# Will this change to a Trainium2 kernel pass its check?

The kernel runs 3 model parts in a row (internvit, dcn, santa) on the 8 cores of one Trainium2 chip. It is written with Tile and Bass and kept as a source tree under src/, which a build step joins into one file. The check builds it, runs it in the instruction-level simulator with the race detector on, and compares the outputs with a reference. The source before the change passes.

## The change

~~~diff
--- a/src/dcn/cross1.py
+++ b/src/dcn/cross1.py
@@ -1,6 +1,6 @@
 from src.dcn import config as cfg
 from src.dcn.cross0 import four, product
-from src.common.types import ACT, ALU, BF16, P
+from src.common.types import ACT, ALU, BF16, LOG_EXP, P
 def turn_rows(k, f, m, turn):
     nc = k.nc
     for i, t in enumerate((m.y0A, m.y0B)):
@@ -12,6 +12,7 @@
 def run(k, d, vm):
     nc, pp = k.nc, k.arena.pp
     with k.flows.section("dcn_cross1") as f:
+        nc.scalar.preload_act_table_set(LOG_EXP)
         w1, w2 = k.stream.view("c1"), k.stream.view("d23", 0)
         for i, h in enumerate("AB"):
             x1, x2, xp, st, h2, x1all, h1all = (getattr(d, n + h) for n in ("x1", "x2", "xp", "st", "h2", "x1all", "h1all"))
--- a/src/dcn/finish.py
+++ b/src/dcn/finish.py
@@ -1,5 +1,5 @@
 from src.dcn import config as cfg
-from src.common.types import ACT, ALU, BF16, LOG_EXP, P
+from src.common.types import ACT, ALU, BF16, P
 def normalize(k, f, d, h):
     nc = k.nc
     xp, stall, mv, rs = (getattr(d, n + h) for n in ("xp", "stall", "mv", "rs"))
@@ -21,17 +21,17 @@
     nc, pp = k.nc, k.arena.pp
     with k.flows.section("dcn_finish") as f:
         w3 = k.stream.view("d23", 1)
-        nc.scalar.preload_act_table_set(LOG_EXP)
-        ready = {h: normalize(k, f, d, h) for h in "AB"}
         out = {}
         for b in range(4):
             h, i = "AB"[b // 2], b % 2
+            if i == 0:
+                ready = normalize(k, f, d, h)
             h2all, xp = getattr(d, "h2all" + h), getattr(d, "xp" + h)
             bank = pp[b // 2][:, i, 0:256]
             for j in range(8):
                 ins = nc.tensor.matmul(bank, h2all[:, j, i * P : (i + 1) * P], w3[:, j, :], start=j == 0, stop=j == 7)
             z = f.pe.tick(ins)
-            f.dve.wait(z, ready[h])
+            f.dve.wait(z, ready)
             out[b] = f.dve.tick(nc.vector.tensor_add(d.y1[:, b, :], bank, xp[:, i, :]))
             if b < 3:
                 turn = pp[2 + b // 2][:, i, :].bitcast(BF16)[:, 0:256].rearrange("p (m q) -> p m q", m=2)
--- a/src/santa/up.py
+++ b/src/santa/up.py
@@ -9,6 +9,7 @@
     r = f.act.tick(nc.scalar.activation(s.rs[:], s.mv[:, :, 1], ACT.Ln, bias=c.eps5[:]))
     f.act.wait(r)
     r = f.act.tick(nc.scalar.activation(s.rs[:], s.rs[:], ACT.Exp, scale=-0.5))
+    nc.scalar.preload_act_table_set(GELU)
     f.pe.wait(m, r)
     for i in range(2):
         for b in range(3):
@@ -41,7 +42,6 @@
             mul(m, j)
     for j in range(12, 16):
         norm.block(j)
-    nc.scalar.preload_act_table_set(GELU)
     out = []
     for bank in range(4):
         for m in (2 * bank, 2 * bank + 1):
--- a/src/schedule.py
+++ b/src/schedule.py
@@ -74,10 +74,9 @@
         vmlp.total(k, m, "B")
         cross1.run(k, d, m)
         for h in "AB":
-            t, src = getattr(d, "h2all" + h), getattr(d, "h2" + h)
-            line.landed(line.gather(t[:], src[:], "R p c -> S p R c"), t[:])
-            t, src = getattr(d, "stall" + h), getattr(d, "st" + h)
-            line.landed(line.gather(t[:], src[:], "R p b c -> S p R b c"), t[:])
+            for n, pattern in (("stall", "R p b c -> S p R b c"), ("h2all", "R p c -> S p R c")):
+                t, src = getattr(d, n + h), getattr(d, n[:2] + h)
+                line.landed(line.gather(t[:], src[:], pattern), t[:])
         line.to_first(s.every0[:], m.y0r[:])
         finish.run(k, d)
         line.landed(line.gather(s.st3all[:], d.st3[:], "R p b c -> S p R b c"), s.st3all[:])
~~~

## Review

The change moves two activation table loads, normalizes half B before block 2, and swaps the gather order of h2all and stall. What does src/dcn/finish.py contain, in particular the body of normalize and the waits that follow it?

~~~text
$ cat -n src/dcn/finish.py | sed -n '1,70p'
1	from src.dcn import config as cfg
2	from src.common.types import ACT, ALU, BF16, LOG_EXP, P
3	def normalize(k, f, d, h):
4	    nc = k.nc
5	    xp, stall, mv, rs = (getattr(d, n + h) for n in ("xp", "stall", "mv", "rs"))
6	    for b in range(2):
7	        ins = nc.vector.bn_aggr(mv[:, b, :], stall[:, :, b, :])
8	    m = f.dve.tick(ins)
9	    f.act.wait(m)
10	    m = f.act.tick(nc.scalar.activation(rs[:], mv[:, :, 1], ACT.Ln, bias=k.c.eps5[:]))
11	    f.act.wait(m)
12	    m = f.act.tick(nc.scalar.activation(rs[:], rs[:], ACT.Exp, scale=-0.5))
13	    f.dve.wait(m)
14	    for b in range(2):
15	        ins = nc.vector.tensor_scalar(xp[:, b, :], xp[:, b, :], mv[:, b, 0:1], rs[:, b : b + 1], ALU.subtract, ALU.mult)
16	    f.dve.wait(f.dve.tick(ins))
17	    wide = lambda t: t[:].unsqueeze(1).broadcast_to([P, 2, 256])
18	    f.dve.wait(f.dve.tick(nc.vector.tensor_mul(xp[:], xp[:], wide(d.gn))))
19	    return f.dve.tick(nc.vector.tensor_add(xp[:], xp[:], wide(d.bb)))
20	def run(k, d):
21	    nc, pp = k.nc, k.arena.pp
22	    with k.flows.section("dcn_finish") as f:
23	        w3 = k.stream.view("d23", 1)
24	        nc.scalar.preload_act_table_set(LOG_EXP)
25	        ready = {h: normalize(k, f, d, h) for h in "AB"}
26	        out = {}
27	        for b in range(4):
28	            h, i = "AB"[b // 2], b % 2
29	            h2all, xp = getattr(d, "h2all" + h), getattr(d, "xp" + h)
30	            bank = pp[b // 2][:, i, 0:256]
31	            for j in range(8):
32	                ins = nc.tensor.matmul(bank, h2all[:, j, i * P : (i + 1) * P], w3[:, j, :], start=j == 0, stop=j == 7)
33	            z = f.pe.tick(ins)
34	            f.dve.wait(z, ready[h])
35	            out[b] = f.dve.tick(nc.vector.tensor_add(d.y1[:, b, :], bank, xp[:, i, :]))
36	            if b < 3:
37	                turn = pp[2 + b // 2][:, i, :].bitcast(BF16)[:, 0:256].rearrange("p (m q) -> p m q", m=2)
38	                f.pe.wait(out[b])
39	                for m in range(2):
40	                    ins = nc.tensor.transpose(turn[:, m, :], d.y1[:, b, m * P : (m + 1) * P], k.c.ident[:])
41	                t = f.pe.tick(ins)
42	                f.dve.wait(out[b])
43	                sm = f.dve.tick(nc.vector.bn_stats(d.st3[:, b, :], d.y1[:, b, :]))
44	                f.act.wait(t)
45	                ym = f.act.tick(nc.scalar.copy(d.y1T[:, :, 64 * b : 64 * b + 64], turn[:, :, 1::2]))
46	        f.finish(sm, d.st3)
47	        f.finish(ym, d.y1T, pp[2], pp[3])
48	        f.finish(out[3], d.y1, pp[0], pp[1], d.gn, d.bb, k.c.eps5, *(getattr(d, n + h) for n in ("xp", "stall", "mv", "rs") for h in "AB"))
49	        f.finish(z, d.h2allA, d.h2allB, k.stream.slot("d23"), k.c.ident)
~~~

Lines 3 to 19 show normalize ticking bn_aggr on DVE, Ln and Exp on ACT, then four DVE steps; line 34 waits on its last tick. Hazards: a table load placed where another activation set is needed, the swapped gather order, and normalize B behind work of half A. What does src/schedule.py run around cross1, the gathers and finish?

~~~text
$ cat -n src/schedule.py | sed -n '1,80p'
1	from types import SimpleNamespace
2	from src.common import consts
3	from src.common.params import Pack
4	from src.common.types import BF16, P
5	from src.dcn import config as dcn
6	from src.dcn import cross0, cross1, finish, weights
7	from src.dcn import plan as dplan
8	from src.internvit import config as vit
9	from src.internvit import enter, half_b, ln1
10	from src.internvit import mlp as vmlp
11	from src.internvit import plan as vplan
12	from src.internvit.attend import Attend
13	from src.santa import config as santa
14	from src.santa import mlp as smlp
15	from src.santa import plan as splan
16	from src.santa.down import reduce
17	def setup(k):
18	    sem, ins = k.tc.alloc_semaphore, k.ins
19	    k.sems = SimpleNamespace(x=[sem(f"x{i}") for i in range(4)], own=[sem(f"own{i}") for i in range(2)], w=[sem(f"w{i}") for i in range(3)], early=sem("early"), late=sem("late"), tail=sem("tail"))
20	    consts.make(k)
21	    k.stream.plan(vit.loads(ins) + dcn.loads(ins) + santa.loads(ins))
22	    k.after_up = {1: "sd0", 3: "sd2"}
23	    place = k.arena.place
24	    v, m, d, s = place("vit", vplan.ENTER), place("mlp", vplan.MLP), place("dcn", dplan.PLACES), place("santa", splan.PLACES)
25	    vars(d).update(vars(place("dcn2", dplan.LATER)))
26	    k.early = Pack(k, vit.EARLY, v.pk0, v.cols0, v.cols0b)
27	    k.late = Pack(k, vit.LATE, v.pk1, v.cols1)
28	    k.tail = Pack(k, dcn.COLUMNS + santa.COLUMNS, d.pk2, d.cols2)
29	    over = k.arena.over_ring
30	    s.every0, s.every1, s.every2 = over("every0", [8, 1024], BF16, 10), over("every1", [8, 1024], BF16, 7), over("every2", [8, 512], BF16, 12)
31	    k.pid, k.spid = k.nc.vector.partition_id(), k.nc.sync.partition_id()
32	    return v, m, d, s
33	def store(k, s, i):
34	    o, every = k.outs[i], (s.every0, s.every1, s.every2)[i]
35	    rows = lambda out, in_: k.nc.sync.dma_start(out=out, in_=in_, cond=k.spid == 0)
36	    if i == 0:
37	        for half in range(2):
38	            rows(o.rearrange("(h r q) c -> h q r c", h=2, r=8)[half], every[64 * half : 64 * half + 64])
39	    elif i == 1:
40	        for b in range(4):
41	            rows(o.rearrange("(b p) (r c) -> b p r c", p=P, r=8)[b], every[:, :, 256 * b : 256 * b + 256])
42	    else:
43	        rows(o[0:P, :].rearrange("p (r c) -> p r c", r=8), every[:, :, 0:256])
44	        rows(o[P:192, :].rearrange("p (r c) -> p r c", r=8), every[0:64, :, 256:512])
45	def arrivals(v, m, d, s):
46	    return [v.mrall, v.gotA, v.gotB, *(getattr(m, n + h) for n in "hg" for h in "AB"), d.yT, d.x1allA, d.h1allA, d.x1allB, d.h1allB, d.stallA, d.stallB, d.h2allA, d.h2allB, s.st3all, s.yall, s.every0, s.every1, s.got0, s.got1, s.every2]
47	def pair(line, out, mine):
48	    line.landed(line.to_sibling(out, mine), out)
49	def run(k):
50	    v, m, d, s = setup(k)
51	    pp, tiles = k.arena.pp, arrivals(v, m, d, s)
52	    att = Attend(k, v, (pp[0], pp[3]), [pp[2][:, i, :] for i in range(2)], [pp[1][:, i, :] for i in range(2)])
53	    with k.x.line(len(tiles), [t[:] for t in tiles]) as line:
54	        ln1.statistics(k, v)
55	        line.landed(line.gather(v.mrall[:], v.mr[:], "R p c -> S p R c"), v.mrall[:])
56	        enter.run(k, v, att)
57	        line.landed(enter.to_owners(line, v.mixa, v.gotA), v.gotA[:])
58	        half_b.run(k, v, m, att)
59	        line.landed(enter.to_owners(line, v.mixb, v.gotB), v.gotB[:])
60	        pair(line, m.hA[:, 1], m.hA[:, 0])
61	        vmlp.first(k, v, m)
62	        pair(line, m.hB[:, 1], m.hB[:, 0])
63	        pair(line, m.gA[:], m.sA[:])
64	        vmlp.total(k, m, "A")
65	        line.landed(line.gather(d.yT[:], m.y0A[:], "R p k j -> S p R k j"), d.yT[:])
66	        vmlp.second_up(k, m, lambda f: weights.load_rows(k, f, d, (s.bd, santa.N + "b_down")), lambda f: weights.fold(k, f))
67	        cross0.run(k, d)
68	        for h in "AB":
69	            for n in ("x1", "h1"):
70	                t, src = getattr(d, f"{n}all{h}"), getattr(d, ("x1h" if n == "x1" else n) + h)
71	                line.landed(line.gather(t[:], src[:], "R p m c -> S p R m c"), t[:])
72	        vmlp.second_down(k, m)
73	        pair(line, m.gB[:], m.sB[:])
74	        vmlp.total(k, m, "B")
75	        cross1.run(k, d, m)
76	        for h in "AB":
77	            t, src = getattr(d, "h2all" + h), getattr(d, "h2" + h)
78	            line.landed(line.gather(t[:], src[:], "R p c -> S p R c"), t[:])
79	            t, src = getattr(d, "stall" + h), getattr(d, "st" + h)
80	            line.landed(line.gather(t[:], src[:], "R p b c -> S p R b c"), t[:])
~~~

The gathers at lines 76 to 80 run per half, h2all then stall. A remaining hazard is a fast core writing stallA into memory a slow core still uses. src/schedule.py names src/dcn/plan.py as the source of PLACES and LATER. At which offsets does that plan put the tiles of finish and of the gathers?

~~~text
$ cat -n src/dcn/plan.py | sed -n '1,70p'
1	from src.common.types import BF16, F32
2	PLACES = {
3	    "yT": ([8, 8, 64], BF16, 0),
4	    "x1allA": ([8, 2, 256], BF16, 8192),
5	    "x1allB": ([8, 2, 256], BF16, 16384),
6	    "h1allA": ([8, 2, 256], BF16, 24576),
7	    "h1allB": ([8, 2, 256], BF16, 32768),
8	    "x1hA": ([2, 256], BF16, 49152),
9	    "own": ([8, 2, 64], BF16, 55296),
10	    "x1A": ([2, 256], F32, 57344),
11	    "x1B": ([2, 256], F32, 63488),
12	    "x1hB": ([2, 256], BF16, 65536),
13	    "h1A": ([2, 256], BF16, 66560),
14	    "gn": ([256], BF16, 69632),
15	    "bn": ([256], BF16, 70144),
16	    "bd3": ([256], BF16, 70656),
17	    "bb": ([256], F32, 71168),
18	    "pk2": ([128], BF16, 72192),
19	    "cols2": ([47], F32, 72448),
20	    "stallA": ([8, 2, 6], F32, 76512),
21	    "stallB": ([8, 2, 6], F32, 76896),
22	    "st3": ([3, 6], F32, 77280),
23	    "stA": ([2, 6], F32, 77376),
24	    "stB": ([2, 6], F32, 77440),
25	    "mvA": ([2, 2], F32, 77504),
26	    "mvB": ([2, 2], F32, 77536),
27	    "rsA": ([2], F32, 77568),
28	    "rsB": ([2], F32, 77600),
29	    "bc0": ([2], F32, 77728),
30	    "h1B": ([2, 256], BF16, 77824),
31	    "h2allA": ([8, 256], BF16, 79872),
32	    "h2allB": ([8, 256], BF16, 83968),
33	}
34	LATER = {
35	    "x2A": ([2, 256], F32, 0),
36	    "x2B": ([2, 256], F32, 2048),
37	    "xpA": ([2, 256], F32, 4096),
38	    "xpB": ([2, 256], F32, 6144),
39	    "h2A": ([256], BF16, 45056),
40	    "h2B": ([256], BF16, 45568),
41	    "y1": ([4, 256], BF16, 47104),
42	    "y1T": ([2, 192], BF16, 49152),
43	}
~~~

The change moves the LOG_EXP load to the head of cross1, whose body has not been printed. Which activation functions and which order of PE, ACT and DVE work does src/dcn/cross1.py contain?

~~~text
$ cat -n src/dcn/cross1.py | sed -n '1,60p'
1	from src.dcn import config as cfg
2	from src.dcn.cross0 import four, product
3	from src.common.types import ACT, ALU, BF16, P
4	def turn_rows(k, f, m, turn):
5	    nc = k.nc
6	    for i, t in enumerate((m.y0A, m.y0B)):
7	        for j in range(8):
8	            ins = nc.tensor.transpose(turn[64 * i : 64 * i + 64, j * P : (j + 1) * P], t[:, j, :], k.c.ident[:])
9	    t = f.pe.tick(ins)
10	    f.act.wait(t)
11	    f.finish(f.act.tick(nc.scalar.copy(m.y0r[:], turn)), m.y0r, m.y0A, m.y0B, k.arena.pp[3], k.c.ident)
12	def run(k, d, vm):
13	    nc, pp = k.nc, k.arena.pp
14	    with k.flows.section("dcn_cross1") as f:
15	        w1, w2 = k.stream.view("c1"), k.stream.view("d23", 0)
16	        for i, h in enumerate("AB"):
17	            x1, x2, xp, st, h2, x1all, h1all = (getattr(d, n + h) for n in ("x1", "x2", "xp", "st", "h2", "x1all", "h1all"))
18	            z1 = pp[0][:, i, :].rearrange("p (m q) -> p m q", m=2)
19	            z = product(k, f, z1, w1, lambda j: x1all[:, j // 2, j % 2, :], 16)
20	            f.finish(z, x1all)
21	            f.dve.wait(z)
22	            for m in range(2):
23	                t = f.dve.tick(nc.vector.scalar_tensor_tensor(four(x2[:, m, :]), four(z1[:, m, :]), k.tail.col(cfg.N + "b_c1", m), d.own[:, 4 * i : 4 * i + 4, m, :], ALU.add, ALU.mult))
24	            f.dve.wait(t)
25	            xm = f.dve.tick(nc.vector.tensor_add(x2[:], x2[:], x1[:]))
26	            z2 = pp[1][:, i, 0:256]
27	            for j in range(16):
28	                ins = nc.tensor.matmul(z2, w2[:, j, :], h1all[:, j // 2, j % 2, :], start=j == 0, stop=j == 15)
29	            z = f.pe.tick(ins)
30	            f.finish(z, h1all)
31	            f.act.wait(z)
32	            hm = f.act.tick(nc.scalar.activation(h2[:], z2, ACT.Relu, bias=k.tail.col(cfg.N + "b_d2", 0)))
33	            f.finish(hm, h2)
34	            turn = pp[2][:, i, :].rearrange("p (b c) -> p b c", b=2)
35	            f.pe.wait(xm)
36	            for b in range(2):
37	                for m in range(2):
38	                    ins = nc.tensor.transpose(turn[:, b, m * P : (m + 1) * P], x2[:, m, b * P : (b + 1) * P], k.c.identf[:])
39	            tm = f.pe.tick(ins)
40	            f.dve.wait(tm)
41	            for b in range(2):
42	                ins = nc.vector.bn_stats(st[:, b, :], turn[:, b, :])
43	            sm = f.dve.tick(ins)
44	            f.finish(sm, st)
45	            f.act.wait(tm, sm)
46	            pm = f.act.tick(nc.scalar.copy(xp[:], turn))
47	            f.finish(pm, xp, x1, x2)
48	        turn_rows(k, f, vm, pp[3][:, 0, :].bitcast(BF16))
49	        f.finish(pm, pp[0], pp[1], pp[2], d.own, d.cols2)
50	        f.finish(tm, k.c.identf, k.stream.slot("c1"), k.stream.slot("d23"))
~~~

The activations after the moved LOG_EXP load in cross1 are Relu and copy in src/dcn/cross1.py lines 32 and 46 and 11. The change also moves the GELU load in src/santa/up.py ahead of the matmul loop, whose steps have not been printed. Every table load and each activation function in src matter now: where do they stand, and what do LOG_EXP and GELU name?

~~~text
$ grep -rnE 'preload_act_table_set|ACT\.|LOG_EXP|GELU|scalar\.(copy|mul|activation)' src
src/internvit/norm2.py:28:        self.xhm = f.act.tick(nc.scalar.copy(self.xh[:], self.x2[:]))
src/internvit/feed.py:20:            ins = nc.scalar.activation(self.m.hid[:, 4 * g + i, :], self.banks[g][:, i, :], ACT.Gelu_apprx_tanh, bias=self.k.late.col(cfg.N + "b_up", 4 * g + i))
src/internvit/mlp.py:4:from src.common.types import ALU, GELU, wide
src/internvit/mlp.py:21:        nc.scalar.preload_act_table_set(GELU)
src/internvit/attend.py:45:        self.exps[n] = f.act.tick(nc.scalar.activation(v.pT[:, n % RING, :], bank, ACT.Exp))
src/internvit/attend.py:60:            self.log = f.act.tick(nc.scalar.activation(rc, self.mixbanks[s % 2][z, :], ACT.Ln))
src/internvit/attend.py:63:            self.inverse = f.act.tick(nc.scalar.activation(rc, rc, ACT.Exp, scale=-1.0))
src/internvit/qkv.py:39:        a = f.act.tick(nc.scalar.activation(dst[0:64, 0, s], bank[0:64, :], ACT.Identity, bias=b0, scale=scale))
src/internvit/ln1.py:3:from src.common.types import ACT, ALU, LOG_EXP, P
src/internvit/ln1.py:9:        nc.scalar.preload_act_table_set(LOG_EXP)
src/internvit/ln1.py:29:        m = f.act.tick(nc.scalar.activation(v.mr[:, 1:2], v.mr[:, 1:2], ACT.Ln, bias=c.eps6[:]))
src/internvit/ln1.py:31:        m = f.act.tick(nc.scalar.activation(v.mr[:, 1:2], v.mr[:, 1:2], ACT.Exp, scale=-0.5))
src/internvit/ln1.py:58:        lane, copy = (f.dve, nc.vector.tensor_copy) if b in DVE_COPIES else (f.act, nc.scalar.copy)
src/dcn/cross0.py:29:                xm = f.act.tick(nc.scalar.copy(x1h[:, m, :], x1[:, m, :]))
src/dcn/cross0.py:34:                ins = nc.scalar.activation(h1[:, m, :], zd[:, m, :], ACT.Relu, bias=k.tail.col(cfg.N + "b_d1", m))
src/dcn/finish.py:2:from src.common.types import ACT, ALU, BF16, LOG_EXP, P
src/dcn/finish.py:10:    m = f.act.tick(nc.scalar.activation(rs[:], mv[:, :, 1], ACT.Ln, bias=k.c.eps5[:]))
src/dcn/finish.py:12:    m = f.act.tick(nc.scalar.activation(rs[:], rs[:], ACT.Exp, scale=-0.5))
src/dcn/finish.py:24:        nc.scalar.preload_act_table_set(LOG_EXP)
src/dcn/finish.py:45:                ym = f.act.tick(nc.scalar.copy(d.y1T[:, :, 64 * b : 64 * b + 64], turn[:, :, 1::2]))
src/dcn/cross1.py:11:    f.finish(f.act.tick(nc.scalar.copy(m.y0r[:], turn)), m.y0r, m.y0A, m.y0B, k.arena.pp[3], k.c.ident)
src/dcn/cross1.py:32:            hm = f.act.tick(nc.scalar.activation(h2[:], z2, ACT.Relu, bias=k.tail.col(cfg.N + "b_d2", 0)))
src/dcn/cross1.py:46:            pm = f.act.tick(nc.scalar.copy(xp[:], turn))
src/common/norm.py:14:    return cm, f.act.tick(nc.scalar.activation(sq[:], c[:], ACT.Square))
src/common/norm.py:18:    m = f.act.tick(nc.scalar.activation(rs[:], sums, ACT.Ln, bias=eps[:], scale=1.0 / width))
src/common/norm.py:20:    return f.act.tick(nc.scalar.activation(rs[:], rs[:], ACT.Exp, scale=-0.5))
src/common/types.py:6:LOG_EXP, GELU = "natural_log_exp_and_others", "gelu_apprx_tanh_and_others"
src/santa/down.py:16:        copy = nc.vector.tensor_copy if n % 2 == 0 else nc.scalar.copy
src/santa/up.py:2:from src.common.types import ACT, ALU, GELU, P
src/santa/up.py:9:    r = f.act.tick(nc.scalar.activation(s.rs[:], s.mv[:, :, 1], ACT.Ln, bias=c.eps5[:]))
src/santa/up.py:11:    r = f.act.tick(nc.scalar.activation(s.rs[:], s.rs[:], ACT.Exp, scale=-0.5))
src/santa/up.py:31:        self.h[j] = f.act.tick(nc.scalar.activation(s.h[:, j, :], t, ACT.Identity, bias=k.tail.col(cfg.N + "b_m", j), scale=k.tail.col(cfg.N + "g_m", j)))
src/santa/up.py:44:    nc.scalar.preload_act_table_set(GELU)
src/santa/up.py:53:            out.append(f.act.tick(nc.scalar.activation(s.hid[:, m, :], banks[bank][:, m % 2, 0:192], ACT.Gelu_apprx_tanh, bias=k.tail.col(cfg.N + "b_up", m))))
~~~

The offsets in src/dcn/plan.py are relative to a base that src/schedule.py takes from k.arena.place. Which file defines place and over_ring?

~~~text
$ grep -rnE 'def (place|over_ring|over)|class Arena|over_ring|BASE|def view|def slot' src
src/schedule.py:29:    over = k.arena.over_ring
src/common/arena.py:12:class Arena:
src/common/arena.py:21:    def over_ring(self, name, free, dtype, slot):
src/common/arena.py:25:    def place(self, layer, places, area=WORK_AT, limit=WORK_BYTES):
src/common/stream.py:11:    def slot(self, key):
src/common/stream.py:13:    def view(self, key, part=0):
src/build.py:181:    def place(name):
~~~

src/common/types.py line 6 names the two sets; Relu and copy now follow LOG_EXP in cross1, and Identity follows GELU in santa. Where do the libraries handle a table load and set membership?

~~~text
$ grep -rnE 'preload_act_table_set|natural_log_exp_and_others|gelu_apprx_tanh_and_others|act_table_set|ActTableLoad|LoadActFuncSet' lib/concourse
(library or docs, not printed)
~~~

The grep placed over_ring and place in src/common/arena.py at lines 21 and 25. Which addresses do the layers get there?

~~~text
$ cat -n src/common/arena.py | sed -n '1,60p'
1	from types import SimpleNamespace
2	from concourse import mybir
3	from src.common.types import BF16, F32, P
4	SLOTS, SLOT_BYTES = 15, 8192
5	CONST_BYTES = 1536
6	RING_AT = 0
7	CONST_AT = RING_AT + SLOTS * SLOT_BYTES
8	WORK_AT = CONST_AT + CONST_BYTES
9	WORK_BYTES = 86 * 1024
10	TOTAL = WORK_AT + WORK_BYTES
11	SIZE = {F32: 4, BF16: 2}
12	class Arena:
13	    def __init__(self, nc, stack):
14	        self.nc = nc
15	        base = -(-nc.sbuf_base // 32) * 32
16	        stack.enter_context(nc.sbuf_tensor("arena", [P, TOTAL + 32], mybir.dt.uint8))
17	        assert base + TOTAL <= nc.sbuf_usable_end
18	        self.base = base
19	        self.ring = [self._at(f"ring{i}", [SLOT_BYTES // 2], BF16, RING_AT + i * SLOT_BYTES) for i in range(SLOTS)]
20	        self.pp = [nc.alloc_psum_tensor(f"pp{i}", [P, 2, 512], F32) for i in range(4)]
21	    def over_ring(self, name, free, dtype, slot):
22	        return self._at(name, free, dtype, RING_AT + slot * SLOT_BYTES)
23	    def _at(self, name, free, dtype, offset):
24	        return self.nc.alloc_sbuf_tensor_at(name, [P, *free], dtype, offset=self.base + offset)
25	    def place(self, layer, places, area=WORK_AT, limit=WORK_BYTES):
26	        out = SimpleNamespace()
27	        for name, (free, dtype, offset) in places.items():
28	            size = SIZE[dtype]
29	            for n in free:
30	                size *= n
31	            assert offset % 32 == 0 and offset + size <= limit, (layer, name, offset, size)
32	            setattr(out, name, self._at(f"{layer}_{name}", free, dtype, area + offset))
33	        return out
~~~

The grep pointed to lib/concourse/act_sets.py lines 20, 52, 205 and 300 for table sets. What happens there when an activation's function is missing from the loaded set?

~~~text
$ cat -n lib/concourse/act_sets.py | sed -n '1,75p'
(library or docs, not printed)
~~~

The act_sets lines say that in a Bass kernel Bacc.insert_act_table_loads puts in a load where an instruction's function is missing from the set known to be loaded, so the activations after the moved loads stay served. src/common/arena.py lines 25 to 32 give layers the same base WORK_AT, so dcn offsets 76512 to 77280 of stallA and stallB can share bytes with vit tiles. Which tiles of src/internvit/plan.py cover those offsets?

~~~text
$ cat -n src/internvit/plan.py | sed -n '1,70p'
1	from src.common.types import BF16, F32
2	ENTER = {
3	    "xs": ([8, 1024], BF16, 0),
4	    "xn": ([3, 1024], BF16, 16384),
5	    "xnT": ([8, 1024], BF16, 22528),
6	    "xl": ([1024], BF16, 16384),
7	    "pT": ([4, 512], BF16, 0),
8	    "rc": ([2, 512], F32, 4096),
9	    "wraw": ([3, 8, 128], BF16, 38912),
10	    "ws": ([3, 8, 128], BF16, 45056),
11	    "qa": ([2, 1024], BF16, 51200),
12	    "ka": ([2, 1024], BF16, 55296),
13	    "va": ([2, 8, 128], BF16, 59392),
14	    "mixa": ([512], BF16, 63488),
15	    "mixb": ([512], BF16, 64512),
16	    "gotA": ([8, 64], BF16, 65536),
17	    "gotB": ([8, 64], BF16, 66560),
18	    "xo": ([1024], BF16, 67584),
19	    "xb": ([8, 128], F32, 69632),
20	    "pk0": ([128], BF16, 73728),
21	    "pk1": ([128], BF16, 73984),
22	    "cols0": ([18], F32, 74496),
23	    "cols0b": ([18], BF16, 74592),
24	    "cols1": ([80], F32, 74656),
25	    "vrow": ([128], BF16, 75168),
26	    "cqk": ([2], F32, 75424),
27	    "cqs": ([1], F32, 75456),
28	    "cv": ([128], F32, 75488),
29	    "st6": ([2, 6], F32, 76000),
30	    "mr": ([2], F32, 76064),
31	    "mrall": ([8, 2], F32, 76096),
32	    "mneg": ([2, 4, 72], BF16, 76512),
33	}
34	MLP = {
35	    "hA": ([2, 8, 64], BF16, 8192),
36	    "xhA": ([8, 64], BF16, 12288),
37	    "xhB": ([8, 64], BF16, 13312),
38	    "sqA": ([8, 64], BF16, 14336),
39	    "sqB": ([8, 64], BF16, 15360),
40	    "rsA": ([64], F32, 16384),
41	    "rsB": ([64], F32, 16640),
42	    "x2A": ([8, 64], F32, 40960),
43	    "cA": ([8, 64], F32, 43008),
44	    "x2B": ([8, 64], F32, 45056),
45	    "cB": ([8, 64], F32, 47104),
46	    "sA": ([8, 64], BF16, 49152),
47	    "sB": ([8, 64], BF16, 50176),
48	    "hid": ([16, 128], BF16, 51200),
49	    "y0A": ([8, 64], BF16, 59392),
50	    "y0B": ([8, 64], BF16, 60416),
51	    "y0r": ([1024], BF16, 61440),
52	    "hB": ([2, 8, 64], BF16, 67584),
53	    "ob": ([8], F32, 77664),
54	    "db": ([8], F32, 77696),
55	    "gA": ([8, 64], BF16, 77824),
56	    "gB": ([8, 64], BF16, 78848),
57	}
~~~

src/internvit/plan.py line 32 puts mneg over the stall bytes. The gathers of x1 and h1 at lines 68 to 71 of src/schedule.py carry the evidence that peers are past cross0. In src/dcn/cross0.py, which work precedes the h1 marks on a core, and which tiles are released?

~~~text
$ cat -n src/dcn/cross0.py | sed -n '1,50p'
1	import concourse.bass as bass
2	from src.dcn import config as cfg
3	from src.dcn import weights
4	from src.common.types import ACT, ALU, BF16, P
5	def product(k, f, bank, w, rhs, n):
6	    for m in range(2):
7	        for j in range(n):
8	            ins = k.nc.tensor.matmul(bank[:, m, :], w[:, j, m * P : (m + 1) * P], rhs(j), start=j == 0, stop=j == n - 1)
9	    return f.pe.tick(ins)
10	def four(ap):
11	    return ap.rearrange("p (r q) -> p r q", r=4)
12	def run(k, d):
13	    nc, pp = k.nc, k.arena.pp
14	    with k.flows.section("dcn_cross0") as f:
15	        const = weights.columns(k, f, d, pp[0][:, 0, :].bitcast(BF16))
16	        f.dve.wait(const)
17	        own = f.dve.tick(nc.vector.tensor_copy(d.own[:], d.yT[:, :, bass.ds((k.pid % 4) * 2, 2), :]))
18	        wc, wd = k.stream.view("c0"), k.stream.view("d1")
19	        marks = []
20	        for i, h in enumerate("AB"):
21	            x1, x1h, h1 = (getattr(d, n + h) for n in ("x1", "x1h", "h1"))
22	            zc, zd = (pp[j][:, i, :].rearrange("p (m q) -> p m q", m=2) for j in (2, 1))
23	            rhs = lambda j: d.yT[:, 4 * i : 4 * i + 4, j, :]
24	            z = product(k, f, zc, wc, rhs, 8)
25	            f.dve.wait(z, own)
26	            for m in range(2):
27	                ins = nc.vector.scalar_tensor_tensor(four(x1[:, m, :]), four(zc[:, m, :]), d.bc0[:, m : m + 1], d.own[:, 4 * i : 4 * i + 4, m, :], ALU.add, ALU.mult)
28	                f.act.wait(f.dve.tick(ins))
29	                xm = f.act.tick(nc.scalar.copy(x1h[:, m, :], x1[:, m, :]))
30	            f.finish(xm, x1, x1h)
31	            z = product(k, f, zd, wd, rhs, 8)
32	            f.act.wait(z, const)
33	            for m in range(2):
34	                ins = nc.scalar.activation(h1[:, m, :], zd[:, m, :], ACT.Relu, bias=k.tail.col(cfg.N + "b_d1", m))
35	            hm = f.act.tick(ins)
36	            f.finish(hm, h1)
37	        f.finish(hm, pp[0], pp[1], pp[2], d.own, d.bc0, d.bb, d.bn, d.bd3, d.pk2, d.cols2, k.c.ident)
38	        f.finish(z, d.yT, k.stream.slot("c0"), k.stream.slot("d1"))
~~~

The mneg tile spans 76512 plus 2 times 4 times 72 times 2 bytes, to 77664, over stallA, stallB and the tiles up to rsB. Which lines in src access mneg, and on which engine?

~~~text
$ grep -rnE mneg src
src/internvit/plan.py:32:    "mneg": ([2, 4, 72], BF16, 76512),
src/internvit/enter.py:50:        f.finish(last, pp[1], v.qa, v.ka, v.va, v.pT, v.xs, v.xn, v.xnT, v.wraw, v.ws, v.vrow, v.cqk, v.cqs, v.cv, v.mrall, v.mneg, v.cols0, v.cols0b, v.cols1, v.pk0, v.pk1, k.c.ident, k.c.ones)
src/internvit/attend.py:23:        self.free[u] = f.dve.tick(nc.vector.tensor_reduce(v.mneg[:, s % 2, qb, 64:65], buf[:], AX.XY, ALU.max, negate=True))
src/internvit/attend.py:29:        buf = self.maxbufs[u][:, 0, :].bitcast(v.mneg.dtype)
src/internvit/attend.py:32:            ins = nc.tensor.transpose(buf[0:72, qb * P : (qb + 1) * P], v.mneg[:, s % 2, qb, :], self.k.c.ident[:])
src/internvit/ln1.py:38:    nc.vector.memset(v.mneg[:], 0.0)
src/internvit/ln1.py:39:    f.finish(f.dve.tick(nc.vector.memset(v.qa[64:128, :, :], 0.0)), v.qa, v.mneg)
~~~

mneg was last seen in attention code. Does the changed kernel pass the check?

## Verdict

1. The change moves two table loads earlier, normalizes half B before block 2 and gathers stall before h2all.
2. Tables: Relu and copy follow LOG_EXP, Identity follows GELU. By act_sets.py lines 19 to 22, Bacc.insert_act_table_loads adds a missing load in a Bass kernel. Closed.
3. Early stall write: stallA and stallB (76512 to 77280) share bytes with mneg (76512 to 77664). Before, the stallA send followed the h2A send, which waits for hm. Now it follows sm, which follows tm; those transposes stand on PE after the h1allA matmuls (cross1.py lines 27 to 45). Peers' h1A comes after their attention work in traced order, so the evidence is likely equal. This risk weighs most.
4. Engine order: the waits written in normalize B name DVE and ACT ticks, and its bn_aggr also needs the gathered stallB; ACT work ahead of it waits for PE blocks 0 and 1, which need no half B result. No cycle.
5. Missing waits: ready is renewed at i == 0, before the reads of xp in both blocks; out[3] follows normalize B, so the release at finish.py line 48 stays true.
6. Still open: scheduler order, likely harmless.

Forecast: passes.

## The check

~~~text
tile_stack_internvit_dcn_santa.py: 32 modules, 1251 lines
Relative error of output 0 in the simulator: 2.823e-03
Relative error of output 1 in the simulator: 4.413e-03
Relative error of output 2 in the simulator: 5.022e-03
1 passed
~~~

## What the pass rests on

The check passed with output errors of 2.823e-03, 4.413e-03 and 5.022e-03. The wait on ready is the candidate guard of the new loop. Which exact lines of src/dcn/finish.py now hold normalize of each half and the wait before tensor_add?

~~~text
$ cat -n src/dcn/finish.py | sed -n '1,49p'
1	from src.dcn import config as cfg
2	from src.common.types import ACT, ALU, BF16, P
3	def normalize(k, f, d, h):
4	    nc = k.nc
5	    xp, stall, mv, rs = (getattr(d, n + h) for n in ("xp", "stall", "mv", "rs"))
6	    for b in range(2):
7	        ins = nc.vector.bn_aggr(mv[:, b, :], stall[:, :, b, :])
8	    m = f.dve.tick(ins)
9	    f.act.wait(m)
10	    m = f.act.tick(nc.scalar.activation(rs[:], mv[:, :, 1], ACT.Ln, bias=k.c.eps5[:]))
11	    f.act.wait(m)
12	    m = f.act.tick(nc.scalar.activation(rs[:], rs[:], ACT.Exp, scale=-0.5))
13	    f.dve.wait(m)
14	    for b in range(2):
15	        ins = nc.vector.tensor_scalar(xp[:, b, :], xp[:, b, :], mv[:, b, 0:1], rs[:, b : b + 1], ALU.subtract, ALU.mult)
16	    f.dve.wait(f.dve.tick(ins))
17	    wide = lambda t: t[:].unsqueeze(1).broadcast_to([P, 2, 256])
18	    f.dve.wait(f.dve.tick(nc.vector.tensor_mul(xp[:], xp[:], wide(d.gn))))
19	    return f.dve.tick(nc.vector.tensor_add(xp[:], xp[:], wide(d.bb)))
20	def run(k, d):
21	    nc, pp = k.nc, k.arena.pp
22	    with k.flows.section("dcn_finish") as f:
23	        w3 = k.stream.view("d23", 1)
24	        out = {}
25	        for b in range(4):
26	            h, i = "AB"[b // 2], b % 2
27	            if i == 0:
28	                ready = normalize(k, f, d, h)
29	            h2all, xp = getattr(d, "h2all" + h), getattr(d, "xp" + h)
30	            bank = pp[b // 2][:, i, 0:256]
31	            for j in range(8):
32	                ins = nc.tensor.matmul(bank, h2all[:, j, i * P : (i + 1) * P], w3[:, j, :], start=j == 0, stop=j == 7)
33	            z = f.pe.tick(ins)
34	            f.dve.wait(z, ready)
35	            out[b] = f.dve.tick(nc.vector.tensor_add(d.y1[:, b, :], bank, xp[:, i, :]))
36	            if b < 3:
37	                turn = pp[2 + b // 2][:, i, :].bitcast(BF16)[:, 0:256].rearrange("p (m q) -> p m q", m=2)
38	                f.pe.wait(out[b])
39	                for m in range(2):
40	                    ins = nc.tensor.transpose(turn[:, m, :], d.y1[:, b, m * P : (m + 1) * P], k.c.ident[:])
41	                t = f.pe.tick(ins)
42	                f.dve.wait(out[b])
43	                sm = f.dve.tick(nc.vector.bn_stats(d.st3[:, b, :], d.y1[:, b, :]))
44	                f.act.wait(t)
45	                ym = f.act.tick(nc.scalar.copy(d.y1T[:, :, 64 * b : 64 * b + 64], turn[:, :, 1::2]))
46	        f.finish(sm, d.st3)
47	        f.finish(ym, d.y1T, pp[2], pp[3])
48	        f.finish(out[3], d.y1, pp[0], pp[1], d.gn, d.bb, k.c.eps5, *(getattr(d, n + h) for n in ("xp", "stall", "mv", "rs") for h in "AB"))
49	        f.finish(z, d.h2allA, d.h2allB, k.stream.slot("d23"), k.c.ident)
~~~

Since src/dcn/finish.py lines 16 to 18 make DVE wait on its own ticks, same-engine order seems to need a semaphore. Which lines of docs say whether the race detector reports two DVE instructions with no wait between them?

~~~text
$ grep -rnE '([Rr]ace detector|RaceCondition).*(engine|in order|pipelin)|same.engine.*(race|wait|RAW)|(race|RAW).*same.engine' docs
(library or docs, not printed)
~~~

Line 34 is the place where the changed loop uses ready, renewed at line 28 for each half; the grep in docs did not show whether the race detector reports unordered DVE pairs. Does removing ready from that wait leave line 35 unordered with line 19 in the check's result?

In src/dcn/finish.py, ready is the DVE mark of the last tensor_add on xp (line 19), and line 34 waits for it before line 35 reads xp. The change renews ready per half, so the wait must follow normalize of half B in the middle of the loop. Without it, line 34 waits for PE alone, and the matmuls of blocks 0 and 2 do not read xp. The read at line 35 is then unordered with the write at line 19 on the same engine, which should likely be reported as a data race.

~~~diff
--- a/src/dcn/finish.py
+++ b/src/dcn/finish.py
@@ -31,7 +31,7 @@
             for j in range(8):
                 ins = nc.tensor.matmul(bank, h2all[:, j, i * P : (i + 1) * P], w3[:, j, :], start=j == 0, stop=j == 7)
             z = f.pe.tick(ins)
-            f.dve.wait(z, ready)
+            f.dve.wait(z)
             out[b] = f.dve.tick(nc.vector.tensor_add(d.y1[:, b, :], bank, xp[:, i, :]))
             if b < 3:
                 turn = pp[2 + b // 2][:, i, :].bitcast(BF16)[:, 0:256].rearrange("p (m q) -> p m q", m=2)
~~~

The build should succeed and the run should stop with a RaceCondition on the DVE, between the write of xpA at line 19 and its read at line 35, likely in block 0.

~~~text
tile_stack_internvit_dcn_santa.py: 32 modules, 1251 lines
E   concourse.bass_interp.WorkerRaceCondition: Worker process crashed during simulation: 1 (exit code 1), 4 (exit code 1), 5 (exit code 1), 7 (exit code 1), 8 (exit code 1)
E   Worker 1 raised bass_rust.RaceCondition: Single-core race (core 0)
E   READ(timed_kernel/dcn2_xpA_226) without proper synchronization with prior op WRITE(timed_kernel/dcn2_xpA_226) which is DVE instruction #112, but this READ is only synchronized with DVE instructions through #111.
E   Prior Instruction I-2727 : DVE TensorTensor wait:S[dve2]>=49 out=[dt.float32@timed_kernel/dcn2_xpA_226_set:[[512, 128], [1, 512]]] in=[dt.float32@timed_kernel/dcn2_xpA_226_set:[[512, 128], [1, 512]], dt.float32@timed_kernel/dcn_bb_194_set:[[256, 128], [0, 2], [1, 256]]] op=AluOpType.add  update:S[dve2]++1 layer=timed_kernel
E   Current Instruction I-2737 : DVE TensorTensor wait:S[pool0]>=3 out=[dt.bfloat16@timed_kernel/dcn2_y1_230_set:[[1024, 128], [1, 256]]] in=[dt.float32@pp0_set:[[1024, 128], [1, 256]], dt.float32@timed_kernel/dcn2_xpA_226_set:[[512, 128], [1, 256]]] op=AluOpType.add  update:S[dve2]++1 layer=timed_kernel
E   Prior WRITE AP: PhysicalAccessPattern(ap=[[512, 128], [1, 512]], offset=0, dtype=dt.float32, dynamic_ap_info=None, memref='timed_kernel/dcn2_xpA_226', memsetref='timed_kernel/dcn2_xpA_226_set', shape_register=None, bass_ap=None)
E   Current READ AP: PhysicalAccessPattern(ap=[[512, 128], [1, 256]], offset=0, dtype=dt.float32, dynamic_ap_info=None, memref='timed_kernel/dcn2_xpA_226', memsetref='timed_kernel/dcn2_xpA_226_set', shape_register=None, bass_ap=None)
E   Shadow view of prior WRITE:1199
E   Shadow view of current READ:1321
E   Prior Instruction Traceback:
E     File "test_sim_stack_internvit_dcn_santa.py", line 1161, in test_tile_stack_internvit_dcn_santa
E       _rtest()
E     File "test_sim_stack_internvit_dcn_santa.py", line 867, in test_tile_stack_internvit_dcn_santa
E       _ret = tile_stack_internvit_dcn_santa_kernel(tc, ins, outs)
E     File "src/main.py:23, in tile_stack_internvit_dcn_santa_kernel
E       schedule__run(k)
E     File "src/schedule.py:81, in schedule__run
E       dcn_finish__run(k, d)
E     File "src/dcn/finish.py:28, in dcn_finish__run
E       ready = dcn_finish__normalize(k, f, d, h)
E     File "src/dcn/finish.py:19, in dcn_finish__normalize
E       return f.dve.tick(nc.vector.tensor_add(xp[:], xp[:], wide(d.bb)))
E   Current Instruction Traceback:
E     File "test_sim_stack_internvit_dcn_santa.py", line 1161, in test_tile_stack_internvit_dcn_santa
E       _rtest()
E     File "test_sim_stack_internvit_dcn_santa.py", line 867, in test_tile_stack_internvit_dcn_santa
E       _ret = tile_stack_internvit_dcn_santa_kernel(tc, ins, outs)
E     File "src/main.py:23, in tile_stack_internvit_dcn_santa_kernel
E       schedule__run(k)
E     File "src/schedule.py:81, in schedule__run
E       dcn_finish__run(k, d)
E     File "src/dcn/finish.py:35, in dcn_finish__run
E       out[b] = f.dve.tick(nc.vector.tensor_add(d.y1[:, b, :], bank, xp[:, i, :]))
E   caused by RuntimeError: in instruction I-2737: OpDebugInfo(OpDebugInfoData { op_name: None, tensorizer_id: None, filename: Some("tile_stack_internvit_dcn_santa.py"), lineno: Some(542), bass_funcname: Some("dcn_finish__run"), kernel_name: Some("test_tile_stack_internvit_dcn_santa:timed_kernel"), 
E   (The other workers' errors are in this exception's `raised`, and on stderr.)
1 failed
~~~

## Why

In src/dcn/finish.py the changed loop calls normalize at i == 0 for each half and keeps its last DVE mark in ready. Line 34 passes that mark to f.dve.wait before line 35 adds bank and xp into d.y1. The changed kernel passed. With ready taken out of line 34, worker 1 raised RaceCondition: the read of xpA at line 35 was not synchronized with the DVE write at line 19. That report names xpA, so it does not isolate xpB, and neither run isolates the swapped stall and h2all gathers or the moved table loads. To carry away: before the change and in the version that passed, the wait ahead of the add into d.y1 names normalize's mark for that half, and the changed kernel without that mark failed with a RaceCondition on xpA.

Read before the verdict: src/dcn/finish.py:1-70, src/schedule.py:1-80, src/dcn/plan.py:1-70, src/dcn/cross1.py:1-60, src/common/arena.py:1-60, lib/concourse/act_sets.py:1-75, src/internvit/plan.py:1-70, src/dcn/cross0.py:1-50.
